# Will this change to a Trainium2 kernel pass its check?

The kernel runs 3 model parts in a row (qformer, siglip, santa) on the 8 cores of one Trainium2 chip. It is written with Tile and Bass and kept as a source tree under src/, which a build step joins into one file. The check builds it, runs it in the instruction-level simulator with the race detector on, and compares the outputs with a reference. The source before the change passes.

## The change

~~~diff
--- a/src/qformer/layer.py
+++ b/src/qformer/layer.py
@@ -48,51 +48,51 @@
         s.keep([started], plan.x, plan.b_o, kit.consts.eye, kit.consts.ones)
         s.rest(plan.mem, plan.memT, plan.w_ck, plan.w_o, kit.consts.zeros)
     stream.batch("w_cq", gate)
-THIRD = range(0, 7), range(7, 10), range(10, 11)
-THIRD_BANK = 7
 def first_close(kit, plan, wires, stream):
     with section(kit, "first_close") as s:
         picked = close.pick(s, plan, plan.all1)
         projected = close.project(s, plan, FIRST, plan.mixT, plan.w_o, picked)
-        paired, keys = [source.pair_weights(s, plan, half, w, "act") for half, w in enumerate((plan.w_ck, plan.w_cv))], []
+        paired, keys = source.pair_weights(s, plan, 0, plan.w_ck, "act"), []
         def fill():
             keys.append(source.keep_keys(s, plan, KEYS_BANK, source.keys(s, plan, KEYS_BANK, KEYS[1])))
-            source.third_head(s, plan, THIRD_BANK, THIRD[0], paired)
+            pace(s, 3, 5)
         normed = close.norm(s, plan, FIRST, (0, 3), projected, plan.x1T, plan.cols_a, fill)
         gate = s.gate(*keys)
-        third = source.third_head(s, plan, THIRD_BANK, THIRD[1])
         s.keep(keys, plan.ck_a)
         s.banks(keys, KEYS_BANK)
-        s.banks([third], THIRD_BANK)
+        s.keep([paired], plan.w_2)
         s.keep([normed[2], normed[5]], plan.x1T)
         s.banks([normed[2]], 0)
         s.banks([normed[5]], 3)
         s.banks([normed[2], normed[5]], *FIRST)
         s.keep(picked, plan.all1)
-        s.rest(plan.mixT, plan.xn, plan.w_o, plan.w_ck, plan.w_cv, plan.w_2, plan.memT)
+        s.rest(plan.mixT, plan.xn, plan.w_o, plan.w_ck, plan.memT)
         s.rest(plan.cols_a, *plan.stats.tensors, kit.consts.eye, kit.consts.power)
     stream.batch("w_co", gate)
     wires.swap("keys a", source.swap(plan, "keys a"))
+THIRD = range(0, 5), range(5, 11)
 SCORES = (4, 5, 6, 7, 0, 1)
 CROSS_MIX = (5, 6)
 def cross_start(kit, plan, wires, stream):
     with section(kit, "cross_start") as s:
+        paired = source.pair_weights(s, plan, 1, plan.w_cv, "act")
         asked = cross.queries(s, plan, 2, ())
-        keys, values = source.keep_third(s, plan, THIRD_BANK, source.third_head(s, plan, THIRD_BANK, THIRD[2]))
-        gate = s.gate(keys)
-        scored = cross.scores(s, plan, SCORES, (0,), [asked[1]])
-        scored += cross.scores(s, plan, SCORES, (1,), [values])
-        third = source.turn_back(s, plan, 3, ())
+        source.third_head(s, plan, 3, THIRD[0], [paired])
+        scored = cross.scores(s, plan, SCORES, (0, 1), [asked[1]])
+        done = source.third_head(s, plan, 3, THIRD[1])
         evacs = [source.values(s, plan, 0, 0, "act"), source.values(s, plan, 2, 1, "dve")]
         tops = [cross.peaks(s, plan, h, SCORES, scored[2 * h : 2 * h + 2]) for h in range(2)]
         exps = cross.exponentials(s, plan, 0, SCORES, tops[:1])
+        keys, values = source.third_keys(s, plan, 3, done), source.third_values(s, plan, 3)
+        gate = s.gate(keys)
+        third = source.turn_back(s, plan, 2, [values])
         out = [evac() for evac in evacs]
         s.keep([keys], plan.ck_b)
         s.keep([*out, third], plan.cv)
         s.banks(out[:1], 0)
         s.banks(out[1:], 1)
-        s.banks([asked[1]], 2)
-        s.banks([third], 3)
+        s.banks([asked[1], third], 2)
+        s.banks([keys, values], 3)
         s.banks(exps[1:], 4, 5)
         s.banks(tops[1:], 6, 7)
         s.keep([asked[1]], plan.cq_a, plan.cq_b)
@@ -104,17 +104,16 @@
     wires.swap("values", source.swap(plan, "values"))
 def cross_attention(kit, plan, wires, stream):
     with section(kit, "cross_attention") as s:
+        exps = [cross.exponentials(s, plan, 1, SCORES, ())]
+        first = cross.turn(s, plan, 0, 2, cross.spread(s, plan, 0, ()))
+        turned = [first("act")]
+        second = cross.turn(s, plan, 1, 3, cross.spread(s, plan, 1, exps[0]))
         scored = cross.scores(s, plan, SCORES, (2,), ())
         gate = s.gate(scored[1])
-        exps = [cross.exponentials(s, plan, 1, SCORES, ())]
-        first = cross.turn(s, plan, 0, 2, cross.spread(s, plan, 0, ()))
-        warm(s, 2, 4)
         tops = cross.peaks(s, plan, 2, SCORES, scored)
-        turned = [first("act")]
         exps.append(cross.exponentials(s, plan, 2, SCORES, [tops]))
-        second = cross.turn(s, plan, 1, 3, cross.spread(s, plan, 1, exps[0]))
         turned.append(second("dve"))
-        warm(s, 3, 4)
+        warm(s, 1, 4)
         marks = [cross.mix(s, plan, CROSS_MIX, h, turned[h]) for h in range(2)]
         third = cross.turn(s, plan, 2, 4, cross.spread(s, plan, 2, exps[1]))
         warm(s, 1, 7)
--- a/src/qformer/source.py
+++ b/src/qformer/source.py
@@ -21,10 +21,10 @@
 def third_head(s, plan, bank, tiles, after=()):
     pairs = [(plan.w_2[:, t, :], plan.memT[:, t, :]) for t in tiles]
     return chain(s, s.kit.f32(bank), pairs, after, start=0 in tiles, stop=K - 1 in tiles)
-def keep_third(s, plan, bank, done):
-    out = s.kit.f32(bank)
-    k_out = add_col(s, "act", plan.ck_b[:, 0, :], out[LOW, :], plan.cols_a[LOW, 13:14], [done])
-    return k_out, copy(s, "act", plan.v_2[HIGH, :], out[HIGH, :])
+def third_keys(s, plan, bank, done):
+    return add_col(s, "act", plan.ck_b[:, 0, :], s.kit.f32(bank)[LOW, :], plan.cols_a[LOW, 13:14], [done])
+def third_values(s, plan, bank):
+    return copy(s, "act", plan.v_2[HIGH, :], s.kit.f32(bank)[HIGH, :])
 def turn_back(s, plan, bank, after):
     spots = s.kit.bf16(bank)[:, 0:256].rearrange("p (m n) -> p m n", m=4)
     flipped = flips(s, [(spots[:, m, :], plan.v_2[HIGH, m * 128 : (m + 1) * 128]) for m in range(4)], after, base=64)
~~~

## Review

The diff moves tiles 0 to 9 of the third-head accumulation from section first_close to cross_start and splits the pair_weights calls. The question for this read is which keep, rest and banks calls the sections in lines 1 to 80 of src/qformer/layer.py make.

~~~text
$ cat -n src/qformer/layer.py | sed -n '1,80p'
1	from src.common.exchange import gather, scatter
2	from src.common.matmul import pace, preload, touch, warm
3	from src.common.order import section
4	from src.common.stream import small
5	from src.qformer import close, cross, fold, mlp, scalars, selfattn, source
6	from src.siglip import config as after
7	ROWS = "R p n -> S p R n"
8	FIRST = (6, 1)
9	def self_attention(kit, plan, wires):
10	    consts = kit.consts
11	    with section(kit, "self_attention") as s:
12	        warm(s, 10, 7)
13	        turned = selfattn.turn(s, plan)
14	        biased = scalars.self_attention(s, plan, 6)
15	        for engine in ("act", "dve"):
16	            s.wait(engine, biased)
17	        warm(s, 1, 7)
18	        scores, v_0, v_1 = selfattn.project(s, plan, turned)
19	        columns = scalars.first_close(s, plan, 2)
20	        exps, v_1 = selfattn.soften(s, plan, scores, v_1)
21	        columns = columns()
22	        marks, turned, mixed = selfattn.mix(s, plan, exps, (v_0, v_1))
23	        s.banks([columns], 2)
24	        s.banks(turned, 4, 0, 5, 3, 7)
25	        s.keep(mixed, plan.mix1)
26	        s.banks([mixed[0]], 6)
27	        s.banks([mixed[1]], 1)
28	        s.keep([marks[2]], plan.xs, plan.x, plan.xqT, plan.xsT, plan.w_q, plan.w_k, plan.w_v)
29	        s.keep([marks[2]], plan.q_a, plan.q_b, plan.k_a, plan.k_b)
30	        s.keep([marks[2]], plan.v, plan.p, plan.pT)
31	        s.rest(plan.cols_self, *plan.soft.tensors, consts.eye, consts.ones)
32	    wires.post("mix1", [gather(plan.all1[:, :, :], plan.mix1[:, :], ROWS)])
33	KEYS = range(0, 3), range(3, 11)
34	KEYS_BANK = 2
35	def source_rows(kit, plan, stream):
36	    with section(kit, "source_rows") as s:
37	        touched = touch(s, 3, plan.w_o[:, 5, 0:384])
38	        started = close.residual(s, FIRST, plan.b_o, plan.x)
39	        tiles = (0, 2, "act"), (1, 3, "dve"), (2, 4, "act"), (3, 0, "dve")
40	        out = [source.turn(s, plan, *tiles[0])]
41	        gate = s.gate(("pe", s.count["pe"]))
42	        out += [source.turn(s, plan, m, bank, engine) for m, bank, engine in tiles[1:]]
43	        out += [source.turn_rest(s, plan, m, bank, "dve") for m, bank in ((0, 7), (2, 5))]
44	        part = source.keys(s, plan, KEYS_BANK, KEYS[0], out[:4])
45	        for mark, bank in zip((*out, part), (2, 3, 4, 0, 7, 5, KEYS_BANK)):
46	            s.banks([mark], bank)
47	        s.banks([started], *FIRST)
48	        s.keep([started], plan.x, plan.b_o, kit.consts.eye, kit.consts.ones)
49	        s.rest(plan.mem, plan.memT, plan.w_ck, plan.w_o, kit.consts.zeros)
50	    stream.batch("w_cq", gate)
51	THIRD = range(0, 7), range(7, 10), range(10, 11)
52	THIRD_BANK = 7
53	def first_close(kit, plan, wires, stream):
54	    with section(kit, "first_close") as s:
55	        picked = close.pick(s, plan, plan.all1)
56	        projected = close.project(s, plan, FIRST, plan.mixT, plan.w_o, picked)
57	        paired, keys = [source.pair_weights(s, plan, half, w, "act") for half, w in enumerate((plan.w_ck, plan.w_cv))], []
58	        def fill():
59	            keys.append(source.keep_keys(s, plan, KEYS_BANK, source.keys(s, plan, KEYS_BANK, KEYS[1])))
60	            source.third_head(s, plan, THIRD_BANK, THIRD[0], paired)
61	        normed = close.norm(s, plan, FIRST, (0, 3), projected, plan.x1T, plan.cols_a, fill)
62	        gate = s.gate(*keys)
63	        third = source.third_head(s, plan, THIRD_BANK, THIRD[1])
64	        s.keep(keys, plan.ck_a)
65	        s.banks(keys, KEYS_BANK)
66	        s.banks([third], THIRD_BANK)
67	        s.keep([normed[2], normed[5]], plan.x1T)
68	        s.banks([normed[2]], 0)
69	        s.banks([normed[5]], 3)
70	        s.banks([normed[2], normed[5]], *FIRST)
71	        s.keep(picked, plan.all1)
72	        s.rest(plan.mixT, plan.xn, plan.w_o, plan.w_ck, plan.w_cv, plan.w_2, plan.memT)
73	        s.rest(plan.cols_a, *plan.stats.tensors, kit.consts.eye, kit.consts.power)
74	    stream.batch("w_co", gate)
75	    wires.swap("keys a", source.swap(plan, "keys a"))
76	SCORES = (4, 5, 6, 7, 0, 1)
77	CROSS_MIX = (5, 6)
78	def cross_start(kit, plan, wires, stream):
79	    with section(kit, "cross_start") as s:
80	        asked = cross.queries(s, plan, 2, ())
~~~

Line 80 of src/qformer/layer.py is inside cross_start. The question for this read is what the sections from line 81 on do with banks, keep and rest calls, and which of them follow cross_start and cross_attention.

~~~text
$ cat -n src/qformer/layer.py | sed -n '81,160p'
81	        keys, values = source.keep_third(s, plan, THIRD_BANK, source.third_head(s, plan, THIRD_BANK, THIRD[2]))
82	        gate = s.gate(keys)
83	        scored = cross.scores(s, plan, SCORES, (0,), [asked[1]])
84	        scored += cross.scores(s, plan, SCORES, (1,), [values])
85	        third = source.turn_back(s, plan, 3, ())
86	        evacs = [source.values(s, plan, 0, 0, "act"), source.values(s, plan, 2, 1, "dve")]
87	        tops = [cross.peaks(s, plan, h, SCORES, scored[2 * h : 2 * h + 2]) for h in range(2)]
88	        exps = cross.exponentials(s, plan, 0, SCORES, tops[:1])
89	        out = [evac() for evac in evacs]
90	        s.keep([keys], plan.ck_b)
91	        s.keep([*out, third], plan.cv)
92	        s.banks(out[:1], 0)
93	        s.banks(out[1:], 1)
94	        s.banks([asked[1]], 2)
95	        s.banks([third], 3)
96	        s.banks(exps[1:], 4, 5)
97	        s.banks(tops[1:], 6, 7)
98	        s.keep([asked[1]], plan.cq_a, plan.cq_b)
99	        s.keep(exps, plan.cp, plan.soft.sm)
100	        s.keep([exps[1], tops[1]], plan.soft.nb)
101	        s.rest(plan.x1T, plan.w_cq, plan.cols_a, plan.ck_a, plan.v_2, plan.w_cv, plan.w_2, plan.memT, kit.consts.eye)
102	    wires.swap("keys b", source.swap(plan, "keys b"))
103	    stream.batch("vec2", gate)
104	    wires.swap("values", source.swap(plan, "values"))
105	def cross_attention(kit, plan, wires, stream):
106	    with section(kit, "cross_attention") as s:
107	        scored = cross.scores(s, plan, SCORES, (2,), ())
108	        gate = s.gate(scored[1])
109	        exps = [cross.exponentials(s, plan, 1, SCORES, ())]
110	        first = cross.turn(s, plan, 0, 2, cross.spread(s, plan, 0, ()))
111	        warm(s, 2, 4)
112	        tops = cross.peaks(s, plan, 2, SCORES, scored)
113	        turned = [first("act")]
114	        exps.append(cross.exponentials(s, plan, 2, SCORES, [tops]))
115	        second = cross.turn(s, plan, 1, 3, cross.spread(s, plan, 1, exps[0]))
116	        turned.append(second("dve"))
117	        warm(s, 3, 4)
118	        marks = [cross.mix(s, plan, CROSS_MIX, h, turned[h]) for h in range(2)]
119	        third = cross.turn(s, plan, 2, 4, cross.spread(s, plan, 2, exps[1]))
120	        warm(s, 1, 7)
121	        turned.append(third("dve"))
122	        marks.append(cross.mix(s, plan, CROSS_MIX, 2, turned[2]))
123	        mixed = selfattn.finish_mix(s, CROSS_MIX, marks, plan.cols_a[:, 16:18], plan.mix2)
124	        s.keep(mixed, plan.mix2)
125	        s.banks([mixed[0]], 5)
126	        s.banks([mixed[1]], 6)
127	        s.banks([exps[1][1], marks[2]], 0, 1, 7)
128	        s.banks([turned[0]], 2)
129	        s.banks([turned[1]], 3)
130	        s.banks([turned[2]], 4)
131	        s.keep([scored[1]], plan.cq_b, plan.ck_b)
132	        s.keep([marks[2]], plan.cv, plan.cpT)
133	        s.rest(plan.cp, plan.cols_a)
134	        s.rest(*plan.soft.tensors, kit.consts.eye)
135	    stream.batch("w_down", gate)
136	    wires.post("mix2", [gather(plan.all2[:, :, :], plan.mix2[:, :], ROWS)])
137	def feed_forward(kit, plan, wires, stream, pack):
138	    consts, rows, sums, banks = kit.consts, (0, 1), (4, 7), (5, 6, 0, 1, 2, 3)
139	    stream.batch("w_v of siglip", kit.lines.opened + 1)
140	    with section(kit, "feed_forward") as s:
141	        preload(s, kit.ACT.Gelu_apprx_tanh)
142	        close.residual_turned(s, rows, plan.b_co, plan.x1T)
143	        columns = scalars.second_close(s, plan, 5), pack.turn(s, 2, "dve")
144	        mlp.start(s, plan, sums)
145	        touch(s, 3, plan.w_co[:, 5, 0:384])
146	        pace(s, 3, 3)
147	        picked = close.pick(s, plan, plan.all2)
148	        s.keep(picked, plan.all2)
149	        s.gate(picked[0])
150	        projected = close.project(s, plan, rows, plan.mixT, plan.w_co, picked)
151	        gate = s.gate(projected[1])
152	        s.keep(projected, plan.w_co)
153	        s.wait("pe", *columns)
154	        normed = close.norm(s, plan, rows, (2, 3), projected, plan.x2T, plan.cols_c, lambda: pace(s, 8, 5))
155	        hid = [mlp.up(s, plan, pack, 0, banks[0], normed), mlp.up(s, plan, pack, 1, banks[1])]
156	        mlp.residual(s, plan, sums)
157	        for m in range(2, 6):
158	            hid.append(mlp.up(s, plan, pack, m, banks[m]))
159	            mlp.down(s, plan, m - 2, sums, hid[m - 2])
160	        mlp.down(s, plan, 4, sums, hid[4])
~~~

src/qformer/layer.py imports section from src/common/order.py at line 3. The question for this read is how keep, rest, banks and gate are defined.

~~~text
$ cat -n src/common/order.py | sed -n '1,57p'
1	from contextlib import contextmanager
2	ENGINES = ("pe", "act", "dve", "pool")
3	RING = 8
4	VECTORS = 3
5	class Lines:
6	    def __init__(self, tc):
7	        names = [*ENGINES, *(f"load{k}" for k in range(RING)), *(f"vec{k}" for k in range(VECTORS))]
8	        self.semaphores = {name: tc.alloc_semaphore(name) for name in names}
9	        self.gate, self.opened = tc.alloc_semaphore("gate"), 0
10	def whole(tensor):
11	    return tensor[tuple(slice(None) for _ in tensor.shape)]
12	class Section:
13	    def __init__(self, kit, lines, done):
14	        self.kit, self.lines, self.done = kit, lines, done
15	        self.count, self.reached, self.first, self.fixed = {}, {}, None, {}
16	        self.engines = {"pe": kit.pe, "act": kit.act, "dve": kit.dve, "pool": kit.pool, "sp": kit.sp}
17	    def mark(self, line, ins, by=1):
18	        ins.then_inc(self.lines[line], by)
19	        self.count[line] = self.count.get(line, 0) + by
20	        self.first = self.first or (line, self.count[line])
21	        return line, self.count[line]
22	    def wait(self, engine, *marks):
23	        for mark in marks:
24	            line, n = mark
25	            if self.reached.get((engine, line), 0) < n:
26	                self.engines[engine].wait_ge(self.lines[line], n)
27	                self.reached[engine, line] = n
28	    def op(self, engine, after, call, *args, **kwargs):
29	        self.wait(engine, *after)
30	        return self.mark(engine, call(*args, **kwargs))
31	    def gate(self, *marks):
32	        self.wait("pool", *marks)
33	        lines = self.kit.lines
34	        self.kit.pool.nop().then_inc(lines.gate, 1)
35	        lines.opened += 1
36	        return lines.opened
37	    def keep(self, marks, *tensors):
38	        for t in tensors:
39	            if id(t) in self.kit.fixed:
40	                self.fixed[id(t)] = t
41	        for line, n in marks:
42	            more = [whole(t) for t in tensors if id(t) not in self.fixed]
43	            self.done.setdefault((self.lines[line], n), []).extend(more)
44	    def rest(self, *tensors):
45	        self.keep([*self.count.items()], *tensors)
46	    def banks(self, marks, *numbers):
47	        self.keep(marks, *(self.kit.arena.banks[k] for k in numbers))
48	@contextmanager
49	def section(kit, name):
50	    done = {}
51	    with kit.tc.tile_critical(name=name, done=done):
52	        s = Section(kit, kit.lines.semaphores, done)
53	        yield s
54	        s.rest()
55	        if s.fixed:
56	            line, n = s.first
57	            done.setdefault((s.lines[line], n), []).extend(whole(t) for t in s.fixed.values())
~~~

The diff changes src/qformer/source.py beside layer.py. The question for this read is which tensors and engines pair_weights, third_head, keep_third and turn_back use.

~~~text
$ cat -n src/qformer/source.py | sed -n '1,43p'
1	from src.common.matmul import add_col, chain, copy, flips
2	from src.qformer import config as c
3	K = c.SOURCE_TILES
4	LOW, HIGH = slice(0, 64), slice(64, 128)
5	def turn(s, plan, m, bank, engine):
6	    spots = s.kit.bf16(bank).rearrange("p (k n) -> p k n", k=8)
7	    flipped = flips(s, [(spots[:, k, :], plan.mem[:, m, k::K]) for k in range(8)])
8	    return copy(s, engine, plan.memT[:, 0:8, m * 128 : (m + 1) * 128], spots, [flipped])
9	def turn_rest(s, plan, m, bank, engine):
10	    spots = s.kit.bf16(bank)[:, : 6 * 128].rearrange("p (k n) -> p k n", k=3)
11	    moves = [(spots[:, k, i * 128 : (i + 1) * 128], plan.mem[:, m + i, 8 + k :: K]) for i in range(2) for k in range(3)]
12	    flipped = flips(s, moves)
13	    return copy(s, engine, plan.memT[:, 8:11, m * 128 : (m + 2) * 128], spots, [flipped])
14	def keys(s, plan, bank, tiles, after=()):
15	    pairs = [(plan.w_ck[:, t, 0:128], plan.memT[:, t, :]) for t in tiles]
16	    return chain(s, s.kit.f32(bank), pairs, after, start=0 in tiles, stop=K - 1 in tiles)
17	def keep_keys(s, plan, bank, done):
18	    return add_col(s, "act", plan.ck_a[:, 0, :], s.kit.f32(bank), plan.cols_a[:, 12:13], [done])
19	def pair_weights(s, plan, half, weights, engine):
20	    return copy(s, engine, plan.w_2[:, :, 64 * half : 64 * half + 64], weights[:, :, 128:192])
21	def third_head(s, plan, bank, tiles, after=()):
22	    pairs = [(plan.w_2[:, t, :], plan.memT[:, t, :]) for t in tiles]
23	    return chain(s, s.kit.f32(bank), pairs, after, start=0 in tiles, stop=K - 1 in tiles)
24	def keep_third(s, plan, bank, done):
25	    out = s.kit.f32(bank)
26	    k_out = add_col(s, "act", plan.ck_b[:, 0, :], out[LOW, :], plan.cols_a[LOW, 13:14], [done])
27	    return k_out, copy(s, "act", plan.v_2[HIGH, :], out[HIGH, :])
28	def turn_back(s, plan, bank, after):
29	    spots = s.kit.bf16(bank)[:, 0:256].rearrange("p (m n) -> p m n", m=4)
30	    flipped = flips(s, [(spots[:, m, :], plan.v_2[HIGH, m * 128 : (m + 1) * 128]) for m in range(4)], after, base=64)
31	    return copy(s, "act", plan.cv[:, 0:4, 128:192], spots, [flipped])
32	def values(s, plan, m, bank, engine):
33	    out = s.kit.f32(bank)
34	    for i in range(2):
35	        at = slice((m + i) * 128, (m + i + 1) * 128)
36	        done = chain(s, out[:, i * 128 : (i + 1) * 128], [(plan.memT[:, t, at], plan.w_cv[:, t, 0:128]) for t in range(K)])
37	    spots = out[:, 0:256].rearrange("p (i n) -> p i n", i=2)
38	    return lambda: copy(s, engine, plan.cv[:, m : m + 2, 0:128], spots, [done])
39	def swap(plan, name):
40	    if name == "values":
41	        return [(plan.cv[:, 4:8, :], plan.cv[:, 0:4, :])]
42	    keys = plan.ck_a if name == "keys a" else plan.ck_b
43	    return [(keys[:, 1, :], keys[:, 0, :])]
~~~

Section.wait in src/common/order.py at lines 22 to 27 shows that an operation waits on what its marks list, and keep registers release points. The question here is what cross.queries, scores, peaks, exponentials, spread, turn and mix read and write, and on which engines.

~~~text
$ cat -n src/qformer/cross.py | sed -n '1,53p'
1	from src.common.matmul import add_col, chain, copy, flips
2	from src.common.softmax import inverse, share
3	from src.qformer import config as c
4	from src.qformer.selfattn import mix_head
5	A, B, LOW = slice(0, 128), slice(128, 192), slice(0, 64)
6	def queries(s, plan, bank, normed):
7	    out = s.kit.f32(bank)
8	    s.wait("pe", *normed)
9	    for at, cols in ((out[:, 0:128], A), (out[LOW, 128:256], B)):
10	        done = chain(s, at, [(plan.w_cq[:, t, cols], plan.x1T[:, t, :]) for t in range(c.TILES)])
11	    a = add_col(s, "dve", plan.cq_a[:, :], out[:, 0:128], plan.cols_a[:, 14:15], [done], scale=c.SCALE)
12	    return a, add_col(s, "dve", plan.cq_b[:, :], out[LOW, 128:256], plan.cols_a[LOW, 15:16], scale=c.SCALE)
13	def head(plan, h):
14	    if h < 2:
15	        at = slice(h * 64, (h + 1) * 64)
16	        return plan.cq_a[at, :], plan.ck_a[at, :, :]
17	    return plan.cq_b[:, :], plan.ck_b[:, :, :]
18	def scores(s, plan, banks, heads, after):
19	    marks = []
20	    for h in heads:
21	        q, k = head(plan, h)
22	        for i in range(2):
23	            out = s.kit.f32(banks[2 * h + i])
24	            marks.append(s.op("pe", after, s.kit.pe.matmul, out, q, k[:, i, :], start=True, stop=True))
25	    return marks
26	def peaks(s, plan, h, banks, scored):
27	    kit, nb, at = s.kit, plan.soft.nb, 4 * h
28	    col = lambda i: nb[:, at + i : at + i + 1]
29	    for i in range(2):
30	        half = kit.f32(banks[2 * h + i])
31	        top = s.op("dve", [scored[i]], kit.dve.tensor_reduce, col(i), half, kit.X, kit.ALU.max, negate=True)
32	    return s.op("dve", [top], kit.dve.tensor_tensor, col(2), col(0), col(1), kit.ALU.min)
33	def exponentials(s, plan, h, banks, top):
34	    kit, soft, at, marks = s.kit, plan.soft, 4 * h, []
35	    for i in range(2):
36	        p, half, col = plan.cp[:, h, i * 512 : (i + 1) * 512], kit.f32(banks[2 * h + i]), slice(at + i, at + i + 1)
37	        how = {"bias": soft.nb[:, at + 2 : at + 3], "scale": 1.0, "accum_out": soft.sm[:, col]}
38	        marks.append(s.op("act", top, kit.act.activation, p, half, kit.ACT.Exp, **how))
39	    return marks
40	def spread(s, plan, h, exps):
41	    kit, sm, at = s.kit, plan.soft.sm, 4 * h
42	    col = lambda i: sm[:, at + i : at + i + 1]
43	    total = s.op("dve", exps, kit.dve.tensor_tensor, col(2), col(0), col(1), kit.ALU.add)
44	    done = inverse(s, plan.soft, slice(at + 2, at + 3), [total])
45	    return share(s, "dve", plan.soft, at + 2, plan.cp[:, h, :], [done])
46	def turn(s, plan, h, bank, shared, after=()):
47	    spots = s.kit.bf16(bank)
48	    cut = lambda t: slice(t * 128, (t + 1) * 128)
49	    flipped = flips(s, [(spots[:, cut(t)], plan.cp[:, h, cut(t)]) for t in range(8)], [shared, *after])
50	    rows = plan.cpT[:, h * 8 : (h + 1) * 8, :].rearrange("p k n -> p (k n)")
51	    return lambda engine: copy(s, engine, rows, spots, [flipped])
52	def mix(s, plan, banks, h, turned):
53	    return mix_head(s, banks, plan.cv, plan.cpT, 8, h, [turned])
~~~

layer.py, source.py and cross.py call chain, copy, flips, warm and pace from src/common/matmul.py. The question for this read is which waits and marks these helpers make, and which bank pace and warm write.

~~~text
$ cat -n src/common/matmul.py | sed -n '1,72p'
1	from concourse import mybir
2	ALU = mybir.AluOpType
3	ACT = mybir.ActivationFunctionType
4	def chain(s, out, pairs, after=(), start=True, stop=True, each=None):
5	    s.wait("pe", *after)
6	    last = len(pairs) - 1
7	    for i, (lhs_t, rhs) in enumerate(pairs):
8	        if each:
9	            s.wait("pe", each[i])
10	        ins = s.kit.pe.matmul(out, lhs_t, rhs, start=start and i == 0, stop=stop and i == last)
11	    return s.mark("pe", ins)
12	def flips(s, moves, after=(), base=0):
13	    s.wait("pe", *after)
14	    for out, in_ in moves:
15	        rows = slice(base, base + in_.shape[0])
16	        ins = s.kit.pe.transpose(out, in_, s.kit.consts.eye[rows, rows])
17	    return s.mark("pe", ins)
18	def columns(s, bank, pieces, out):
19	    kit = s.kit
20	    for col, first, row in pieces:
21	        spot = kit.f32(bank)[first : first + row.shape[1], col : col + 1]
22	        ins = kit.pe.matmul(spot, row, kit.consts.ones[:, 0:1], start=True, stop=True)
23	    made = s.mark("pe", ins)
24	    return lambda engine: copy(s, engine, out[:, :], kit.f32(bank)[:, : out.shape[1]], [made])
25	def add_col(s, engine, out, in_, col, after=(), scale=None):
26	    if engine == "act":
27	        return s.op("act", after, s.kit.act.activation, out, in_, ACT.Identity, bias=col)
28	    call = s.engines[engine].tensor_scalar
29	    if scale is None:
30	        return s.op(engine, after, call, out, in_, col, None, ALU.add)
31	    return s.op(engine, after, call, out, in_, col, scale, ALU.add, ALU.mult)
32	def preload(s, func, after=()):
33	    consts = s.kit.consts
34	    mark = s.op("act", after, s.kit.act.activation, consts.spill[:, :], consts.zeros[:, 0:1], func)
35	    s.keep([mark], consts.spill)
36	    if s.kit.fixed:
37	        s.keep([mark], consts.zeros)
38	    return mark
39	def warm(s, n, bank):
40	    zeros = s.kit.consts.zeros
41	    for _ in range(n):
42	        ins = s.kit.pe.matmul(s.kit.f32(bank), zeros[:, :128], zeros[:, :], start=True, stop=True)
43	    mark = s.mark("pe", ins)
44	    s.keep([mark], zeros)
45	    return mark
46	def touch(s, bank, weights):
47	    zeros, n = s.kit.consts.zeros, weights.shape[1]
48	    return chain(s, s.kit.f32(bank)[:, :n], [(zeros[:, :128], weights)])
49	PAUSE = 300
50	def pace(s, rounds, bank):
51	    kit, zeros = s.kit, s.kit.consts.zeros
52	    if s.count.get("pe"):
53	        s.wait("pe", ("pe", s.count["pe"]))
54	    kit.pe.nop(cycle_cnt=1)
55	    for k in range(rounds):
56	        ins = kit.pe.matmul(kit.f32(bank), zeros[:, :128], zeros[:, :], start=True, stop=True)
57	        if k < rounds - 1:
58	            kit.pe.nop(cycle_cnt=PAUSE)
59	    paced = s.mark("pe", ins)
60	    s.banks([paced], bank)
61	    s.keep([paced], zeros)
62	    return paced
63	def affine_col(s, engine, out, in_, gain, bias, after=()):
64	    if engine == "act":
65	        return s.op("act", after, s.kit.act.activation, out, in_, ACT.Identity, bias=bias, scale=gain)
66	    return s.op(engine, after, s.engines[engine].tensor_scalar, out, in_, gain, bias, ALU.mult, ALU.add)
67	def copy(s, engine, out, in_, after=(), scale=None):
68	    if scale is not None and engine != "act":
69	        return s.op(engine, after, s.engines[engine].tensor_scalar, out, in_, scale, None, ALU.mult)
70	    if engine == "act":
71	        return s.op("act", after, s.kit.act.activation, out, in_, ACT.Copy, scale=1.0 if scale is None else scale)
72	    return s.op(engine, after, s.engines[engine].tensor_copy, out, in_)
~~~

The kit.fixed set decides in src/common/order.py whether a tensor is released at the section's first mark. The question is where kit.fixed and the plan tensors w_2, v_2, w_cv and w_ck are used across src.

~~~text
$ grep -rnE 'fixed|\bw_2\b|v_2\b|w_cv|w_ck|line_up\(|"a1"|"a2"|memT' src
src/schedule.py:39:        stream.batch("w_ck", flight=5)
src/schedule.py:86:    kit.fixed = {id(t) for t in kit.consts.read_only}
src/common/norm.py:10:        self.tensors = list(kit.line_up(zone, {f"{name}_{k}": f32(n) for k, n in sizes}, at).values())
src/common/kit.py:17:        self.fixed = set()
src/common/arena.py:8:    "a1": 22528,
src/common/arena.py:9:    "a2": 26880,
src/common/arena.py:36:    def line_up(self, zone, items, at=0):
src/common/order.py:15:        self.count, self.reached, self.first, self.fixed = {}, {}, None, {}
src/common/order.py:39:            if id(t) in self.kit.fixed:
src/common/order.py:40:                self.fixed[id(t)] = t
src/common/order.py:42:            more = [whole(t) for t in tensors if id(t) not in self.fixed]
src/common/order.py:55:        if s.fixed:
src/common/order.py:57:            done.setdefault((s.lines[line], n), []).extend(whole(t) for t in s.fixed.values())
src/common/consts.py:7:        at = kit.line_up(
src/common/matmul.py:36:    if s.kit.fixed:
src/common/softmax.py:8:        placed = kit.line_up(zone, {f"{name}_{k}": ([rows, n], F32) for k in ("nb", "sm", "rc")}, at)
src/qformer/layer.py:49:        s.rest(plan.mem, plan.memT, plan.w_ck, plan.w_o, kit.consts.zeros)
src/qformer/layer.py:57:        paired, keys = [source.pair_weights(s, plan, half, w, "act") for half, w in enumerate((plan.w_ck, plan.w_cv))], []
src/qformer/layer.py:72:        s.rest(plan.mixT, plan.xn, plan.w_o, plan.w_ck, plan.w_cv, plan.w_2, plan.memT)
src/qformer/layer.py:101:        s.rest(plan.x1T, plan.w_cq, plan.cols_a, plan.ck_a, plan.v_2, plan.w_cv, plan.w_2, plan.memT, kit.consts.eye)
src/qformer/source.py:8:    return copy(s, engine, plan.memT[:, 0:8, m * 128 : (m + 1) * 128], spots, [flipped])
src/qformer/source.py:13:    return copy(s, engine, plan.memT[:, 8:11, m * 128 : (m + 2) * 128], spots, [flipped])
src/qformer/source.py:15:    pairs = [(plan.w_ck[:, t, 0:128], plan.memT[:, t, :]) for t in tiles]
src/qformer/source.py:20:    return copy(s, engine, plan.w_2[:, :, 64 * half : 64 * half + 64], weights[:, :, 128:192])
src/qformer/source.py:22:    pairs = [(plan.w_2[:, t, :], plan.memT[:, t, :]) for t in tiles]
src/qformer/source.py:27:    return k_out, copy(s, "act", plan.v_2[HIGH, :], out[HIGH, :])
src/qformer/source.py:30:    flipped = flips(s, [(spots[:, m, :], plan.v_2[HIGH, m * 128 : (m + 1) * 128]) for m in range(4)], after, base=64)
src/qformer/source.py:36:        done = chain(s, out[:, i * 128 : (i + 1) * 128], [(plan.memT[:, t, at], plan.w_cv[:, t, 0:128]) for t in range(K)])
src/qformer/plan.py:32:        after = {"memT": bf(128, c.SOURCE_TILES, c.OWN), "w_2": bf(128, c.SOURCE_TILES, 128), "v_2": bf(128, c.OWN)}
src/qformer/plan.py:33:        self.memT, self.w_2, self.v_2 = lay("a1", after).values()
src/qformer/plan.py:34:        self.w_ck, self.w_cv, self.w_o, self.w_co = lay(
src/qformer/plan.py:35:            "a2",
src/qformer/plan.py:37:                "w_ck": bf(128, c.SOURCE_TILES, c.COLS),
src/qformer/plan.py:38:                "w_cv": bf(128, c.SOURCE_TILES, c.COLS),
src/qformer/plan.py:65:        placed = kit.line_up(
src/qformer/plan.py:99:        for name, tensor in kit.line_up("vec", items, at).items():
src/qformer/loads.py:14:    yield load(by_blocks, "w_ck")
src/qformer/loads.py:15:    yield load(by_blocks, "w_cv")
src/santa/plan.py:10:            **lay("a2", {"w_kv": bf(c.TILES, 2, 128 * c.THIN)}),
src/siglip/plan.py:12:            **lay("a2", {"s_w_o": bf(128, c.TILES, c.DIM)}),
(41 lines in all)
~~~

layer.py imports from src/common/stream.py at line 4 and passes gates to stream.batch. The question for this read is how the stream's loads wait on the gate and on which queue they are issued.

~~~text
$ cat -n src/common/stream.py | sed -n '1,42p'
1	from src.common.order import RING, section
2	class Stream:
3	    def __init__(self, kit, loads):
4	        self.kit, self.todo, self.turn = kit, list(loads), 0
5	    def batch(self, until, gate=None, flight=RING):
6	        kit, started = self.kit, []
7	        with section(kit, "stream") as s:
8	            if gate is not None:
9	                kit.sp.wait_ge(kit.lines.gate, gate)
10	            name, vectors = None, {}
11	            while name != until:
12	                name, tensor, parts = self.todo.pop(0)
13	                if name.startswith("vec"):
14	                    vectors.setdefault(name, []).extend(t for t, _, _ in parts)
15	                    for _, dst, src in parts:
16	                        s.mark(name, kit.sp.dma_start(dst, src), 16)
17	                    continue
18	                marks = []
19	                for dst, src in parts:
20	                    line = f"load{self.turn % RING}"
21	                    self.turn += 1
22	                    if len(started) >= flight:
23	                        s.wait("sp", started[-flight])
24	                    started.append(s.mark(line, kit.sp.dma_start(dst, src), 16))
25	                    marks.append(started[-1])
26	                s.keep(marks, tensor)
27	            for line, tensors in vectors.items():
28	                s.keep([(line, s.count[line])], *unique(tensors))
29	def unique(tensors):
30	    return {id(tensor): tensor for tensor in tensors}.values()
31	def small(s, line, queue, loads):
32	    for _, dst, src in loads:
33	        mark = s.mark(line, s.engines[queue].dma_start(dst, src), 16)
34	    s.keep([mark], *unique(tensor for tensor, _, _ in loads))
35	def by_rows(name, tensor, src):
36	    return name, tensor, [(tensor[:, :, :], src.rearrange("(k p) n -> p k n", p=128))]
37	def by_blocks(name, tensor, src):
38	    return name, tensor, [(tensor[:, :, :], src.rearrange("(p k) n -> p k n", p=128))]
39	def row(tensor, src, at=0):
40	    rows, n = tensor.shape[0], src.shape[0]
41	    src = src.unsqueeze(0)
42	    return tensor, tensor[:, at : at + n], src if rows == 1 else src.to_broadcast([rows, n])
~~~

src/common/order.py opens each section through tile_critical with a done map. src/common/stream.py shows loads waiting on kit.lines.gate at line 9. The question for this grep is which lines of docs describe tile_critical and done.

~~~text
$ grep -rnE tile_critical docs
(library or docs, not printed)
~~~

The grep for w_ck and w_cv pointed to src/qformer/loads.py lines 14 and 15. The question for this read is the order of the loads, which decides whether w_cv and w_co come with a gate that cross_start needs.

~~~text
$ cat -n src/qformer/loads.py | sed -n '1,32p'
1	from src.common.stream import by_blocks, by_rows, row
2	from src.qformer import config as c
3	def early_vectors(kit, plan):
4	    ins = kit.ins
5	    rows = lambda *names: [row(getattr(plan, name), ins["qformer_" + name]) for name in names]
6	    return rows("b_k", "b_q", "b_v"), rows("b_ck", "g_a", "b_a", "b_cq", "b_cv", "b_o")
7	def source(kit, plan):
8	    ins = kit.ins
9	    load = lambda order, name: order(name, getattr(plan, name), ins["qformer_" + name])
10	    yield "x", plan.xs, [(plan.xs[:, :, :], ins["qformer_x"].rearrange("(i p) n -> p i n", p=128))]
11	    yield from (load(by_blocks, name) for name in ("w_k", "w_q", "w_v"))
12	    yield "w_o", plan.w_o, mix_rows(plan.w_o, ins["qformer_w_o"])
13	    yield load(by_blocks, "mem")
14	    yield load(by_blocks, "w_ck")
15	    yield load(by_blocks, "w_cv")
16	    yield load(by_blocks, "w_cq")
17	    yield "w_co", plan.w_co, mix_rows(plan.w_co, ins["qformer_w_co"])
18	    yield load(by_blocks, "w_up")
19	    yield load(by_rows, "w_down")
20	def late_vectors(kit, plan, pack):
21	    ins = kit.ins
22	    yield from pack.load_flat("b_up", ins["qformer_b_up"])
23	    for name in ("b_co", "b_down", "g_m", "b_m", "g_c", "b_c"):
24	        yield row(getattr(plan, name), ins["qformer_" + name])
25	def mix_rows(dst, src):
26	    grouped = src.rearrange("(g j) n -> j g n", j=c.COLS)
27	    pairs = src.rearrange("(j h r) n -> h r j n", h=2, r=c.COLS)
28	    return [
29	        (dst[:, 0:4, :], grouped[0:128, :, :]),
30	        (dst[0:64, 4:6, :], pairs[0, 128:192, :, :]),
31	        (dst[64:128, 4:6, :], pairs[1, 128:192, :, :]),
32	    ]
~~~

The docs grep pointed to docs/trainium-docs/programming-models/02-tile.md lines 118, 128 and 140 for section bodies and the done map. The question is when an engine enters a section with done, and what a tensor kept at several marks waits for.

~~~text
$ cat -n docs/trainium-docs/programming-models/02-tile.md | sed -n '114,172p'
(library or docs, not printed)
~~~

The split in cross_start depends on the number of source tiles; the question for this grep is what src/qformer/config.py sets for SOURCE_TILES, TILES, HEADS and the other sizes.

~~~text
$ grep -rnE = src/qformer/config.py
1:DIM = 768
2:TILES = DIM // 128
3:HALF = 128
4:POSITIONS = 256
5:HEAD = 64
6:HEADS = 3
7:COLS = HEAD * HEADS
8:SOURCE = 1024
9:OWN = 512
10:SOURCE_DIM = 1408
11:SOURCE_TILES = SOURCE_DIM // 128
12:HIDDEN = 768
13:SCALE = 0.125
14:EPS = 1e-5
~~~

config.py gives DIM 768 and SOURCE_DIM 1408, hence 11 source tiles. In the changed first_close the other banks that layer.py names are (6, 1), (0, 3) and key bank 2, so pace on bank 5 meets none of them. Not shown are feed_forward's tail and the scheduler's Rust code. The question for the check is whether the changed kernel passes with these orders.

## Verdict

1. The third head, so far on bank 7 with tiles 0 to 9 in first_close and the last tile in cross_start, now runs whole in cross_start on bank 3; turn_back moves to bank 2, and cross_attention is reordered.
2. w_2: the first half is written by ACT in first_close and kept at paired; the second half is written by ACT in cross_start, and PE waits on that mark (source.py 19 to 23). w_cv leaves first_close; loads.py 15 and stream.batch("w_cq") bring it under the gate of source_rows, so no cycle follows.
3. Bank 3: ranges 0-4 and 5-10 cover 11 tiles with start and stop set. third_keys waits on done and third_values follows it on ACT; the bank is released at both marks.
4. Bank 2: scores makes PE wait on asked[1] before turn_back, which waits on values.
5. Scores of heads 0 and 1 use banks 4 to 7 with one mark per matmul, and peaks waits on those marks.
6. cross_attention: flips of head 1 wait on spread, which waits on ACT exponentials; scores for head 2 follow on PE, peaks follow on DVE. ACT, DVE and PE orders form no cycle. Banks 0 and 1 get section-edge waits from done (02-tile.md 151 to 153).
7. Counts: each engine line rises on one engine; the gate rises on Pool in unchanged order.
8. The weightiest risk is bank 2 or 3 reuse; the waits above close it. The scheduler's own code stays unread and is weighed as likely sound.

Forecast: passes.

## The check

~~~text
tile_stack_qformer_siglip_santa.py: 40 modules, 1869 lines
Relative error of output 0 in the simulator: 4.841e-03
Relative error of output 1 in the simulator: 5.892e-03
Relative error of output 2 in the simulator: 6.664e-03
1 passed
~~~

## What the pass rests on

The check passed on 8 cores, with relative errors of 4.841e-03, 5.892e-03 and 6.664e-03. Before the change, scores for head 1 waited on values; now turn_back itself names values. The question is whether that wait alone orders the PE read of v_2 after the ACT write.

In cross_start, third_values writes v_2[HIGH, :] on ACT, and turn_back transposes those bytes on PE into bank 2. Between the instructions of one section's body Tile itself puts no waits, so the mark values passed to turn_back is what orders the read after the write. PE also waits on paired, an earlier ACT mark, and on asked[1], a DVE mark, and neither covers third_values. With an empty list the flips may run before the copy from bank 3, so the race detector should report a PE read and an ACT write of v_2 that nothing orders.

~~~diff
--- a/src/qformer/layer.py
+++ b/src/qformer/layer.py
@@ -85,7 +85,7 @@
         exps = cross.exponentials(s, plan, 0, SCORES, tops[:1])
         keys, values = source.third_keys(s, plan, 3, done), source.third_values(s, plan, 3)
         gate = s.gate(keys)
-        third = source.turn_back(s, plan, 2, [values])
+        third = source.turn_back(s, plan, 2, ())
         out = [evac() for evac in evacs]
         s.keep([keys], plan.ck_b)
         s.keep([*out, third], plan.cv)
~~~

The likely outcome is a data race: RaceCondition on v_2 between the PE transposes of turn_back and the ACT copy of third_values.

~~~text
tile_stack_qformer_siglip_santa.py: 40 modules, 1869 lines
E   concourse.bass_interp.WorkerRaceCondition: Worker process crashed during simulation: 1 (exit code 1), 2 (exit code 1), 3 (exit code 1), 4 (exit code 1), 5 (exit code 1), 6 (exit code 1), 7 (exit code 1), 8 (exit code 1)
E   Worker 1 raised bass_rust.RaceCondition: Single-core race (core 0)
E   READ(timed_kernel/v_2_125) without proper synchronization with prior op WRITE(timed_kernel/v_2_125) which is Activation instruction #32, but this READ is only synchronized with Activation instructions through #28.
E   Prior Instruction I-926 : ACT Activation out=[dt.bfloat16@timed_kernel/v_2_125_set+32768:[[512, 64], [1, 512]]] in=[dt.float32@bank3_set+32768:[[512, 64], [1, 512]], 0, 1, 0] func=ActivationFunctionType.Copy  update:S[act]++1 layer=timed_kernel
E   Current Instruction I-929 :  PE Matmult out=[dt.bfloat16@bank2_set:[[1024, 128], [1, 64]]] in=[dt.bfloat16@timed_kernel/eye_96_set+8256:[[128, 64], [1, 64]], dt.bfloat16@timed_kernel/v_2_125_set+32768:[[512, 64], [1, 128]]] start_tensor_calc=True stop_tensor_calc=True is_transpose=True tile_size=(64, 128) tile_position=(64, 0)  layer=timed_kernel
E   Prior WRITE AP: PhysicalAccessPattern(ap=[[512, 64], [1, 512]], offset=32768, dtype=dt.bfloat16, dynamic_ap_info=None, memref='timed_kernel/v_2_125', memsetref='timed_kernel/v_2_125_set', shape_register=None, bass_ap=None)
E   Current READ AP: PhysicalAccessPattern(ap=[[512, 64], [1, 128]], offset=32768, dtype=dt.bfloat16, dynamic_ap_info=None, memref='timed_kernel/v_2_125', memsetref='timed_kernel/v_2_125_set', shape_register=None, bass_ap=None)
E   Shadow view of prior WRITE:559
E   Shadow view of current READ:575
E   Prior Instruction Traceback:
E     File "test_sim_stack_qformer_siglip_santa.py", line 1161, in test_tile_stack_qformer_siglip_santa
E       _rtest()
E     File "test_sim_stack_qformer_siglip_santa.py", line 867, in test_tile_stack_qformer_siglip_santa
E       _ret = tile_stack_qformer_siglip_santa_kernel(tc, ins, outs)
E     File "src/main.py:6, in tile_stack_qformer_siglip_santa_kernel
E       schedule__run(tc, ins, outs)
E     File "src/schedule.py:43, in schedule__run
E       qformer_layer__cross_start(kit, one, wires, stream)
E     File "src/qformer/layer.py:86, in qformer_layer__cross_start
E       keys, values = qformer_source__third_keys(s, plan, 3, done), qformer_source__third_values(s, plan, 3)
E     File "src/qformer/source.py:27, in qformer_source__third_values
E       return common_matmul__copy(s, "act", plan.v_2[qformer_source__HIGH, :], s.kit.f32(bank)[qformer_source__HIGH, :])
E     File "src/common/matmul.py:71, in common_matmul__copy
E       return s.op("act", after, s.kit.act.activation, out, in_, common_matmul__ACT.Copy, scale=1.0 if scale is None else scale)
E     File "src/common/order.py:30, in op
E       return self.mark(engine, call(*args, **kwargs))
E   Current Instruction Traceback:
E     File "test_sim_stack_qformer_siglip_santa.py", line 1161, in test_tile_stack_qformer_siglip_santa
E       _rtest()
E     File "test_sim_stack_qformer_siglip_santa.py", line 867, in test_tile_stack_qformer_siglip_santa
E       _ret = tile_stack_qformer_siglip_santa_kernel(tc, ins, outs)
E     File "src/main.py:6, in tile_stack_qformer_siglip_santa_kernel
E       schedule__run(tc, ins, outs)
E     File "src/schedule.py:43, in schedule__run
E       qformer_layer__cross_start(kit, one, wires, stream)
E     File "src/qformer/layer.py:88, in qformer_layer__cross_start
E       third = qformer_source__turn_back(s, plan, 2, ())
E     File "src/qformer/source.py:30, in qformer_source__turn_back
E       flipped = common_matmul__flips(s, [(spots[:, m, :], plan.v_2[qformer_source__HIGH, m * 128 : (m + 1) * 128]) for m in range(4)], after, base=64)
E     File "src/common/matmul.py:16, in common_matmul__flips
E       ins = s.kit.pe.transpose(out, in_, s.kit.consts.eye[rows, rows])
E   caused by RuntimeError: in instruction I-929: OpDebugInfo(OpDebugInfoData { op_name: None, tensorizer_id: None, filename: Some("tile_stack_qformer_siglip_santa.py"), lineno: Some(274), bass_funcname: Some("common_matmul__flips"), kernel_name: Some("test_tile_stack_qformer_siglip_santa:timed_kernel"), 
E   (The other workers' errors are in this exception's `raised`, and on stderr.)
1 failed
~~~

## Why

In src/qformer/layer.py, cross_start has third_values write v_2[HIGH, :] on ACT and turn_back transpose those bytes on PE. The changed kernel passes turn_back the mark values, so PE waits on the act semaphore for that copy. With that list emptied, the check stopped with RaceCondition: the PE read of v_2 was synchronized with Activation instructions through #28, while the write was #32. The runs isolate this wait alone, not the moves to banks 2 and 3, the split of THIRD or the new order in cross_attention.

The PE transposes of v_2 held where a PE wait on the mark of the ACT copy stood ahead of them, in turn_back itself or, before the change, in the scores of head 1, and raced where that wait was taken away.

Read before the verdict: src/qformer/layer.py:1-80, src/qformer/layer.py:81-160, src/common/order.py:1-57, src/qformer/source.py:1-43, src/qformer/cross.py:1-53, src/common/matmul.py:1-72, src/common/stream.py:1-42, src/qformer/loads.py:1-32, docs/trainium-docs/programming-models/02-tile.md:114-172.
